# Will this change to a Trainium2 kernel pass its check?

The kernel runs 3 model parts in a row (switch, bloom560, glmedge) on the 8 cores of one Trainium2 chip. It is written with Tile and Bass and kept as a source tree under src/, which a build step joins into one file. The check builds it, runs it in the instruction-level simulator with the race detector on, and compares the outputs with a reference. The source before the change passes.

## The change

~~~diff
--- a/src/bloom560/sections.py
+++ b/src/bloom560/sections.py
@@ -27,9 +27,8 @@
     ):
         glm_front.constants(k)
         def loads():
-            load.load_up(k, (2, 7))
+            load.load_up(k, (2, 5, 6, 7))
             load.load_row_biases(k)
-            load.load_down(k, range(5))
         warm(k, 3, 16)
         attention.attention(k, loads)
 def feed(k):
@@ -40,7 +39,7 @@
         act="ps mv2 shift2 z3 h3t gm2f bm2f hid2 cols r3",
         dve="st2 mv2 shift2 z3 h3t gm2f bm2f junk3 r3 strip3 own3 g3 g3f w3u",
     ):
-        late = load.load_down(k, (5, 6, 7))
+        late = load.load_down(k, range(8))
         gain = glm_load.load_gain(k)
         warm(k, 2, 12)
         ticks = outproj.project(k)
--- a/src/common/exchange.py
+++ b/src/common/exchange.py
@@ -8,11 +8,11 @@
             inc = cc.remote_dma_broadcast_einops(out, in_, remote_sem=sem, local_sem=cc.sems[-1], **pattern)
             cc.wait_inc(sem, inc, acquire=[out])
             cc.wait_inc(cc.sems[-1], k.nc.gpsimd.remote_dma_broadcast_local_sem_inc, acquire_for_writing=[in_], block_collective=True)
-def gather_through_hbm(k, parts):
-    bufs = [k.nc.dram_tensor(f"{out.display_name}_pair", [128, 8, in_.size() // 128], BF, addr_space="Shared") for out, in_ in parts]
-    exchange(k, [(buf[:, :, :], in_) for buf, (_, in_) in zip(bufs, parts)], repeat="R p f -> S p R f")
-    for buf, (out, _) in zip(bufs, parts):
-        k.nc.sync.dma_start(out=out[:].rearrange("p r k t -> p r (k t)"), in_=buf[:, :, :])
+def gather_halves(k, halves):
+    (one, first), (two, second) = halves
+    pair = k.nc.dram_tensor("gathered", [128, *two.shape[1:]], BF, addr_space="Shared")[:, :, :]
+    exchange(k, [(one, first), (pair, second)], repeat="R p f -> S p R f")
+    k.nc.sync.dma_start(out=two, in_=pair)
 def on_rank0(k, work):
     for arm in k.tc.SwitchCoreId([mybir.EngineType.SP], n=128):
         if arm.logical % 8 == 0:
--- a/src/schedule.py
+++ b/src/schedule.py
@@ -1,5 +1,5 @@
 from src.bloom560 import sections as bloom
-from src.common.exchange import blocks_to_rank0, exchange, gather_through_hbm, on_rank0, rows_to_rank0
+from src.common.exchange import blocks_to_rank0, exchange, gather_halves, on_rank0, rows_to_rank0
 from src.glmedge import sections as glm
 from src.switch import sections as switch
 from src.switch.fallback import fallback, read_flag
@@ -16,7 +16,8 @@
         exchange(k, [(a.back_in[:], a.back[:])], rearrange=ROWS, sizes=dict(j=16))
         fallback(k, flag)
         bloom.begin(k)
-        gather_through_hbm(k, [(out, a.z2t[:, c, :, :].rearrange("p k t -> p (k t)")) for c, out in enumerate((a.zall2_0, a.zall2_1))])
+        flat = lambda tile: tile.rearrange("p r k t -> p r (k t)")
+        gather_halves(k, [(flat(out[:]), a.z2t[:, c, :, :].rearrange("p k t -> p (k t)")) for c, out in enumerate((a.zall2_0, a.zall2_1))])
         bloom.attend(k)
         exchange(k, [(a.got2[:], a.mix2[:])], rearrange=HEADS)
         store_y0 = rows_to_rank0(k, a.y0b, None, k.outs[0])
--- a/src/switch/sections.py
+++ b/src/switch/sections.py
@@ -35,7 +35,6 @@
         bloom_load.load_qkv(k, left_out)
         bloom_load.load_vectors(k)
         columns.load_turned(k)
-        bloom_load.load_out_projection(k)
         k.pool.wait(nc.tensor, ident)
         ready, last = {}, {}
         for i in range(4):
@@ -92,7 +91,8 @@
         tail = k.pool(nc.gpsimd.memset(a.hid1[:, :, experts.SLOTS :], 0.0))
         ready = experts.compaction(k)
         k.pe.wait(nc.sync, k.pe.n)
-        bloom_load.load_up(k, (0, 1, 3, 4, 5, 6))
+        bloom_load.load_out_projection(k)
+        bloom_load.load_up(k, (0, 1, 3, 4))
         aside = prepare.alongside(k)
         hid = experts.gate_up(k, ready, aside)
         for _ in aside:
~~~

## Review

The change moves the weight loads for up, down and out projection between sections and sends the first half of one gather straight into its tile. This reads src/bloom560/sections.py: which tiles are live and which loads stand in each section?

~~~text
$ cat -n src/bloom560/sections.py | sed -n '1,70p'
1	from src.bloom560 import attention, front, load, mlp, outproj, prepare
2	from src.common.norm import LN_EXP
3	from src.common.order import finished, section
4	from src.common.warm import warm
5	from src.glmedge import front as glm_front
6	from src.glmedge import load as glm_load
7	from src.glmedge import mlp as glm_mlp
8	from src.switch import combine
9	def begin(k):
10	    with section(
11	        k, "bloom_norm",
12	        pe="ps comb back_in ident z2 zeros",
13	        act="ps y0b mv2 z2t",
14	        dve="y0b st2 mv2 z2 qa2 qb2 v2",
15	    ):
16	        warm(k, 6, 4)
17	        front.norm(k, *combine.combine(k))
18	        finished(k, k.dve, "z2t", "ps")
19	        prepare.pad(k)
20	def attend(k):
21	    with section(
22	        k, "bloom_attention",
23	        pe="ps ident wqkv2 zall2_0 zall2_1 vt2 qa2 qb2 k2 p2 pt2 v2 nat2 zeros",
24	        act="ps bias2 qa2 vt2 v2 s2 negm2 p2 pt2",
25	        dve="ps bias2 qb2 k2 alibi2 negm2 s2 pt2 rec2 nat2 mix2",
26	        pool="strip3",
27	    ):
28	        glm_front.constants(k)
29	        def loads():
30	            load.load_up(k, (2, 7))
31	            load.load_row_biases(k)
32	            load.load_down(k, range(5))
33	        warm(k, 3, 16)
34	        attention.attention(k, loads)
35	def feed(k):
36	    nc = k.nc
37	    with section(
38	        k, "bloom_mlp",
39	        pe="ps zeros ones brow2 ident y0b got2 wo2 z3 h3t hid2 y1b " + " ".join(f"wd2_{i}" for i in range(8)),
40	        act="ps mv2 shift2 z3 h3t gm2f bm2f hid2 cols r3",
41	        dve="st2 mv2 shift2 z3 h3t gm2f bm2f junk3 r3 strip3 own3 g3 g3f w3u",
42	    ):
43	        late = load.load_down(k, (5, 6, 7))
44	        gain = glm_load.load_gain(k)
45	        warm(k, 2, 12)
46	        ticks = outproj.project(k)
47	        k.pe.wait(nc.sync, ticks[1])
48	        loaded = glm_load.load_gate_up(k) | {"g": gain}
49	        ready = outproj.norm(k, ticks)
50	        glm_front.own_rows(k)
51	        gelu = mlp.up(k, ready)
52	        finished(k, k.pe, *(f"wu2_{i}" for i in range(8)))
53	        k.pe.wait(nc.sync, k.pe.n)
54	        glm_load.load_down(k)
55	        nc.scalar.preload_act_table_set(LN_EXP)
56	        glm_mlp.fold(k, loaded, "gate", range(8))
57	        glm_mlp.fold(k, loaded, "up", range(4))
58	        done = mlp.down(k, gelu, late)
59	        glm_front.scale(k, *glm_front.round_rows(k, done))
60	        finished(k, k.dve, "z4", "ps", "w3g")
61	        glm_mlp.fold(k, loaded, "up", range(4, 8))
~~~

The file showed that attend loads up parts 2 and 7 and down parts 0 to 4, and that feed loads down 5 to 7 as late. The names of the loaders' files are still to be seen: which files exist in src?

~~~text
$ wc -l src/*
    1 src/NAME
   47 src/bloom560/attention.py
    4 src/bloom560/config.py
   22 src/bloom560/front.py
   36 src/bloom560/load.py
   35 src/bloom560/mlp.py
   49 src/bloom560/outproj.py
   23 src/bloom560/plan.py
   57 src/bloom560/prepare.py
   34 src/bloom560/qkv.py
   61 src/bloom560/sections.py
  206 src/build.py
   35 src/common/arena.py
   16 src/common/columns.py
   44 src/common/constants.py
   48 src/common/exchange.py
   25 src/common/kernel.py
   16 src/common/norm.py
   32 src/common/order.py
   88 src/common/softmax.py
   21 src/common/stream.py
    4 src/common/warm.py
    3 src/glmedge/config.py
   32 src/glmedge/front.py
   13 src/glmedge/load.py
   66 src/glmedge/mlp.py
   16 src/glmedge/plan.py
   18 src/glmedge/sections.py
   29 src/main.py
   31 src/schedule.py
   31 src/switch/attention.py
   12 src/switch/combine.py
    6 src/switch/config.py
   69 src/switch/experts.py
   48 src/switch/fallback.py
   48 src/switch/front.py
   23 src/switch/load.py
   47 src/switch/outproj.py
   43 src/switch/plan.py
   59 src/switch/qkv.py
   69 src/switch/route.py
  103 src/switch/sections.py
 1670 total
~~~

The section file names load.load_up, load.load_down and load_row_biases of src/bloom560/load.py. This reads that file: on which queue does each load go, and what does each return or wait for?

~~~text
$ cat -n src/bloom560/load.py | sed -n '1,80p'
1	from src.common import columns
2	from src.common.kernel import src
3	def load_qkv(k, zeros):
4	    st, a, ins = k.stream, k.a, k.ins
5	    k.pool.wait(k.nc.sync, zeros)
6	    for i, name in enumerate("qkv"):
7	        w = ins[f"bloom560_w_{name}"]
8	        st.load(a.wraw2, a.wraw2[:, i, :, :], w[0:768, :].rearrange("(p k) c -> p k c", p=128))
9	        st.load(a.wext2, a.wext2[0:42, i, :, :], w[768:1020, :].rearrange("(p k) c -> p k c", p=42))
10	        st.load(a.wext2, a.wext2[42:43, i, 0:4, :], w[1020:1024, :].rearrange("(p k) c -> p k c", p=1))
11	    for ext, name in ((a.gx2, "bloom560_g_a"), (a.bx2, "bloom560_b_a")):
12	        columns.direct(k, ext, name, 6, first=768, rows=42)
13	        st.load(ext, ext[42:43, 0:4], ins[name][1020:1024].rearrange("(p k) -> p k", p=1))
14	def load_vectors(k):
15	    st, a, ins = k.stream, k.a, k.ins
16	    for tile, name in ((a.ga2, "bloom560_g_a"), (a.ba2, "bloom560_b_a")):
17	        columns.direct(k, tile, name, 6)
18	    for tile, name in ((a.gm2, "bloom560_g_m"), (a.bm2, "bloom560_b_m")):
19	        columns.direct(k, tile, name, 8)
20	    st.load(a.slope2, a.slope2[:], src(ins["bloom560_slope"], 0, (0, 128), (1, 2)))
21	def load_out_projection(k):
22	    w = k.ins["bloom560_w_o"][:, :].rearrange("(k p) c -> p k c", p=128)
23	    for i in range(0, 8, 4):
24	        k.stream.load(k.a.wo2, k.a.wo2[:, i : i + 4, :], w[:, i : i + 4, :])
25	def load_up(k, chunks):
26	    w = k.ins["bloom560_w_up"][:, :].rearrange("(p k) f -> p k f", p=128)
27	    for c in chunks:
28	        tile = getattr(k.a, f"wu2_{c}")
29	        k.stream.load(tile, tile[:], w[:, c, :])
30	def load_down(k, chunks):
31	    w = k.ins["bloom560_w_down"][:, :].rearrange("(c k p) f -> c p k f", p=128, k=4)
32	    tiles = {c: getattr(k.a, f"wd2_{c}") for c in chunks}
33	    return {c: k.stream.load(tile, tile[:], w[c, :, :, :]) for c, tile in tiles.items()}
34	def load_row_biases(k):
35	    for i, name in enumerate(("b_o", "b_down")):
36	        k.stream.load(k.a.brow2, k.a.brow2[0:1, i, :], k.ins[f"bloom560_{name}"][:].unsqueeze(0))
~~~

The loaders pass each tile to k.stream.load, one DMA per part, and src/common/stream.py is listed with 21 lines. This reads it: which queue issues the load, what does it signal, and does it wait for earlier use of the tile?

~~~text
$ cat -n src/common/stream.py | sed -n '1,21p'
1	RING = 16
2	class Stream:
3	    def __init__(self, tc):
4	        self.queue = tc.nc.sync
5	        self.ring = [tc.alloc_semaphore(f"load{i}") for i in range(RING)]
6	        self.next, self.counts, self.done = 0, [0] * RING, {}
7	    def reset(self):
8	        self.counts, self.done = [0] * RING, {}
9	    def load(self, tensor, out, in_):
10	        i = self.next
11	        self.next = (i + 1) % RING
12	        sem = self.ring[i]
13	        if self.counts[i]:
14	            self.queue.wait_ge(sem, self.counts[i])
15	        self.queue.dma_start(out=out, in_=in_).then_inc(sem, 16)
16	        self.counts[i] += 16
17	        self.done.setdefault((sem, self.counts[i]), []).append(tensor[:])
18	        return sem, self.counts[i]
19	def landed(engine, *tickets):
20	    for sem, count in tickets:
21	        engine.wait_ge(sem, count)
~~~

Each load goes on the sync queue over a ring of 16 semaphores, and records the tensor in done; the one wait that stream.load itself adds is for the load 16 places earlier in the same section. This reads src/common/order.py: how do section and finished use done?

~~~text
$ cat -n src/common/order.py | sed -n '1,32p'
1	from contextlib import contextmanager
2	class Counter:
3	    def __init__(self, tc, name, engine):
4	        self.sem, self.engine, self.n = tc.alloc_semaphore(name), engine, 0
5	        self.seen = {}
6	    def __call__(self, ins, by=1):
7	        ins.then_inc(self.sem, by)
8	        self.n += by
9	        return self.n
10	    def wait(self, engine, tick):
11	        if tick > self.seen.get(engine, 0):
12	            engine.wait_ge(self.sem, tick)
13	            self.seen[engine] = tick
14	    def reset(self):
15	        self.n, self.seen = 0, {}
16	def finished(k, counter, *names):
17	    k.early.setdefault((counter.sem, counter.n), []).extend(getattr(k.a, x)[:] for x in names)
18	@contextmanager
19	def section(k, name, **uses):
20	    counters = dict(pe=k.pe, act=k.act, dve=k.dve, pool=k.pool)
21	    for c in counters.values():
22	        c.reset()
23	    k.stream.reset()
24	    k.early, done = {}, {}
25	    with k.tc.tile_critical(name=name, done=done):
26	        yield
27	        for which, names in uses.items():
28	            c = counters[which]
29	            assert c.n, (name, which)
30	            done.setdefault((c.sem, c.n), []).extend(getattr(k.a, x)[:] for x in names.split())
31	        for key, tensors in (*k.early.items(), *k.stream.done.items()):
32	            done.setdefault(key, []).extend(tensors)
~~~

A section resets the counters and the counts of the ring and hands Tile a done map in which a load's tensor is paired with its ring count. This reads src/bloom560/plan.py: at which places and beside which neighbours do wu2_5, wu2_6, wo2, wd2_0 to wd2_7, zall2_0 and zall2_1 lie?

~~~text
$ cat -n src/bloom560/plan.py | sed -n '1,23p'
1	from src.common.arena import A0, BF, F32, W0, WD2, WO2, WQ2, WU2, stack
2	PLAN = {
3	    **{f"wd2_{c}": (WD2 + 8192 * c, [4, 1024], BF) for c in range(8)},
4	    **{f"wu2_{c}": (WU2 + 8192 * c, [4096], BF) for c in range(8)},
5	    **stack(WO2, ("wo2", [8, 1024], BF)),
6	    **stack(WQ2, ("wraw2", [3, 6, 128], BF), ("wqkv2", [6, 3, 128], BF), end=A0),
7	    **stack(WU2 + 16_384, ("wext2", [3, 6, 128], BF), end=WU2 + 21_504),
8	    **stack(W0 + 40_960, ("s2", [2, 1024], F32), ("p2", [2, 1024], BF), ("pt2", [2, 1024], BF), end=W0 + 57_344),
9	    **stack(W0 + 57_344, ("alibi2", [2, 1024], F32), end=WU2),
10	    **stack(
11	        A0,
12	        ("y0b", [768], BF), ("z2", [768], BF), ("z2t", [2, 6, 64], BF), ("qa2", [1024], BF), ("qb2", [1024], BF), ("k2", [1024], BF),
13	        ("vt2", [1024], BF), ("v2", [8, 2, 65], BF), ("nat2", [4, 64], BF), end=A0 + 22_016,
14	    ),
15	    **stack(A0 + 22_016, ("zall2_0", [8, 6, 64], BF), ("zall2_1", [8, 6, 64], BF), ("mix2", [8, 128], BF), ("got2", [8, 128], BF)),
16	    **stack(A0 + 22_016, ("hid2", [32, 128], BF), ("h3t", [8, 128], BF), ("z3", [1024], BF)),
17	    **stack(A0 + 38_944, ("y1b", [1024], BF), ("brow2", [2, 1024], BF), end=A0 + 45_088),
18	    **stack(
19	        A0 + 47_136,
20	        ("slope2", [2], BF), ("ga2", [6], BF), ("ba2", [6], BF), ("gx2", [6], BF), ("bx2", [6], BF), ("ga2f", [6], F32), ("gx2f", [6], F32),
21	        ("gm2", [8], BF), ("bm2", [8], BF), ("gm2f", [8], F32), ("bm2f", [8], F32), ("negm2", [16], F32), ("rec2", [8], F32), ("bias2", [4], F32), ("st2", [4, 6], F32), ("mv2", [2], F32), ("shift2", [1], F32), end=A0 + 48_160,
22	    ),
23	}
~~~

zall2_0 starts at A0+22016. Which switch tiles lie on wu2_5 and wu2_6 in src/switch/plan.py?

~~~text
$ cat -n src/switch/plan.py | sed -n '1,43p'
1	from src.common.arena import A0, BF, F32, I32, WD2, WU2, stack
2	from src.switch.config import SLOTS
3	E0 = WD2
4	N0 = WU2 + 37_376
5	PLAN = {
6	    **stack(E0, ("w_e_gate", [6, 1536], BF), ("w_e_up", [6, 1536], BF), ("w_e_down", [12, 768], BF), end=WU2),
7	    **stack(N0, ("w_raw", [3, 6, 192], BF), ("w_qkv", [6, 3, 128], BF), ("wo1", [8, 768], BF), end=WU2 + 65_536),
8	    **stack(WU2 + 28_672, ("xo", [768], BF)),
9	    **stack(WU2 + 30_720, ("bias_a", [1920], BF), ("bias_b", [1408], BF), end=N0),
10	    **stack(A0, ("x1all", [8, 768], BF), ("h1t", [6, 1024], BF)),
11	    **stack(WU2 + 24_576, ("rb1", [1024], F32)),
12	    **stack(A0, ("s1", [2, 1024], F32), ("p1", [2, 1024], BF), ("pt1", [2, 1024], BF), ("nat1", [4, 64], BF)),
13	    **stack(A0 + 24_576, ("qa1", [1024], BF), ("k1", [1024], BF), ("v1", [8, 2, 65], BF), ("qb1", [512], BF), ("mix1", [8, 128], BF), ("got1", [8, 128], BF)),
14	    **stack(
15	        A0 + 35_872,
16	        ("sel", [2, 128], BF), ("comb", [2, 128], BF), ("compact", [2, 256], BF), ("expand", [2, 2, 128], BF),
17	        ("sent_in", [2, 768], BF), ("back_in", [2, 768], BF),
18	    ),
19	    **stack(WU2 + 21_504, ("junk_v", [768], BF), ("junk_s", [768], BF)),
20	    **stack(
21	        A0,
22	        ("h1", [768], BF), ("sent", [2, 768], BF), ("hc", [6, SLOTS], BF), ("hid1", [12, 192], BF), ("eo", [2, 768], BF),
23	        ("back", [2, 768], BF), ("relu1", [2, SLOTS], F32), end=A0 + 22_016,
24	    ),
25	    **stack(
26	        A0 + 48_160,
27	        ("r1", [8], F32), ("r1h", [8], BF), ("r1l", [8], BF), ("negm1", [12], F32), ("rec1", [4], F32), ("rr", [8], F32), ("rhl", [2], BF), end=A0 + 48_640,
28	    ),
29	}
30	FALLBACK = stack(
31	    A0 + 18_912,
32	    ("fh", [768], BF), ("ft", [6, 128], BF), ("facc", [768], F32), ("fw", [2, 6, 128], BF), ("fd", [768], BF), ("frelu", [128], F32),
33	    ("fhid", [128], BF), ("fgate", [1], F32), ("fterm", [2, 768], BF), end=A0 + 35_872,
34	)
35	ROUTE = stack(
36	    WU2 + 61_184,
37	    ("count", [256], F32),
38	    ("pos16", [2, 16], F32),
39	    ("row16", [2], F32),
40	    ("counti", [256], I32),
41	    ("gown", [8], BF), ("gownf", [8], F32), ("gall", [8, 8], BF), ("mown", [8], BF), ("mall", [8, 8], BF), ("mine", [8], BF), ("mexp", [8, 16], BF),
42	    ("rank", [8], F32), ("val", [2, 2], F32), ("nrow", [2], F32), ("nrowb", [2], BF), ("cnt", [64], F32), ("selg", [2, 128], BF), ("ncmax", [12], F32), ("flag", [2], I32), end=WU2 + 65_536,
43	)
~~~

By the printed sizes, w_raw and w_qkv run over wu2_5, and wo1 over wu2_5 and wu2_6. This reads src/common/exchange.py, where gather_halves replaces gather_through_hbm: how does exchange issue its broadcast, which waits does it build, and what guards the final DMA from the shared DRAM buffer?

~~~text
$ cat -n src/common/exchange.py | sed -n '1,48p'
1	from concourse import mybir
2	from concourse.replica_groups import get_cc_xor_peer_info
3	from src.common.arena import BF
4	from src.common.kernel import CORES
5	def exchange(k, parts, **pattern):
6	    with k.tc.collective(replica_groups=CORES, shared_outs=[out for out, _ in parts], sems=len(parts) + 1) as cc:
7	        for (out, in_), sem in zip(parts, cc.sems):
8	            inc = cc.remote_dma_broadcast_einops(out, in_, remote_sem=sem, local_sem=cc.sems[-1], **pattern)
9	            cc.wait_inc(sem, inc, acquire=[out])
10	            cc.wait_inc(cc.sems[-1], k.nc.gpsimd.remote_dma_broadcast_local_sem_inc, acquire_for_writing=[in_], block_collective=True)
11	def gather_through_hbm(k, parts):
12	    bufs = [k.nc.dram_tensor(f"{out.display_name}_pair", [128, 8, in_.size() // 128], BF, addr_space="Shared") for out, in_ in parts]
13	    exchange(k, [(buf[:, :, :], in_) for buf, (_, in_) in zip(bufs, parts)], repeat="R p f -> S p R f")
14	    for buf, (out, _) in zip(bufs, parts):
15	        k.nc.sync.dma_start(out=out[:].rearrange("p r k t -> p r (k t)"), in_=buf[:, :, :])
16	def on_rank0(k, work):
17	    for arm in k.tc.SwitchCoreId([mybir.EngineType.SP], n=128):
18	        if arm.logical % 8 == 0:
19	            work()
20	def to_rank0(k, part, every, place):
21	    tc = k.tc
22	    with tc.collective(replica_groups=CORES, shared_outs=[every], sems=1, stream=part.tensor.name) as cc:
23	        for arm in tc.SwitchCoreId([mybir.EngineType.Pool], n=128):
24	            rank = arm.logical % 8
25	            if rank:
26	                peer = get_cc_xor_peer_info(arm.logical, rank, node_id_4=arm.node_id_4)
27	                route = dict(pid=peer.peer_pid, routing_id=peer.peer_routing_id, dma_engine_mask=peer.peer_dma_mask)
28	                cc.remote_dma(place(rank), part, remote_sem=cc.sems[0], **route)
29	                continue
30	            cc.wait_entry_barrier(synchronizes=[])
31	            masks = [get_cc_xor_peer_info(arm.logical ^ r, r, node_id_4=arm.node_id_4).peer_dma_mask for r in range(1, 8)]
32	            cc.wait_inc(cc.sems[0], sum(mask.bit_count() for mask in masks), acquire=[every])
33	def rows_to_rank0(k, tile, every, out):
34	    sync, n = k.nc.sync, tile.shape[1]
35	    through_hbm = every is None
36	    every = k.nc.dram_tensor(f"{tile.display_name}_all", [8, 128, n], BF) if through_hbm else every
37	    rows = out[:, :].rearrange("(b r j) f -> b j r f", b=4, r=8)
38	    sync.dma_start(out=rows[:, :, 0, :], in_=tile[:])
39	    def store():
40	        for b in range(4):
41	            part = every[1:, 32 * b : 32 * b + 32, :].rearrange("r j f -> j r f") if through_hbm else every[32 * b : 32 * b + 32, 1:, :]
42	            sync.dma_start(out=rows[b, :, 1:, :], in_=part)
43	    to_rank0(k, tile[:], every[:, :, :], (lambda rank: every[rank, :, :]) if through_hbm else (lambda rank: every[:, rank, :]))
44	    return store
45	def blocks_to_rank0(k, tile, every, out):
46	    k.nc.sync.dma_start(out=out[0:16, :], in_=tile[0:16, :])
47	    to_rank0(k, tile[0:16, :], every[:, :], lambda rank: every[16 * rank : 16 * rank + 16, :])
48	    on_rank0(k, lambda: k.nc.sync.dma_start(out=out[16:, :], in_=every[16:, :]))
~~~

Hazards so far: zall2_0 now takes remote writes and shares bytes with facc, fw and fd; wu2_5, wu2_6 and wo2 load later; wd2_0 to wd2_4 load in feed. Which glmedge tiles lie there by src/glmedge/plan.py?

~~~text
$ cat -n src/glmedge/plan.py | sed -n '1,16p'
1	from src.common.arena import A0, BF, F32, WO2, WU2, stack
2	PLAN = {
3	    **stack(WO2, ("w3g", [2, 8, 768], BF), ("w3u", [2, 8, 768], BF), end=A0 + 22_016),
4	    **stack(WU2, ("wd3", [6, 2048], BF)),
5	    **stack(A0 + 22_016, ("part3", [2048], BF), ("parts3", [2048], BF)),
6	    **stack(A0 + 22_016, ("z4", [1024], BF)),
7	    **stack(WU2 + 24_576, ("y2all", [2048], BF), ("y1all", [8, 1024], BF), ("y2b", [2048], BF)),
8	    **stack(A0 + 30_208, ("hid3", [6, 128], BF), ("gate3", [768], F32), ("x4", [8, 128], BF), ("junk3", [512], BF), end=A0 + 38_400),
9	    **stack(A0 + 45_088, ("x4n", [1024], BF)),
10	    **stack(
11	        A0 + 38_400,
12	        ("own3", [128], BF), ("r3", [2], F32), ("g3", [2, 8], BF), ("g3f", [2, 8], F32),
13	        end=A0 + 38_944,
14	    ),
15	    **stack(A0 + 48_160, ("strip3", [240], BF)),
16	}
~~~

The glmedge tiles w3g, from WO2, and wd3, from WU2, load later in feed. The mlp file decides how the late down parts are awaited in feed. This reads src/bloom560/mlp.py: which tickets does down wait for, on which engine, and in what order are wd2 parts used?

~~~text
$ cat -n src/bloom560/mlp.py | sed -n '1,35p'
1	from src.bloom560.config import FT, KT
2	from src.bloom560.outproj import HALVES, row_bias
3	from src.common.columns import turned
4	from src.common.kernel import ACTF
5	def up(k, ready):
6	    nc, a, pe, act, s = k.nc, k.a, k.pe, k.act, k.nc.scalar
7	    ticks = []
8	    for g in range(FT // 4):
9	        bank = a.bank(3 + g % 4)
10	        if g >= 4:
11	            act.wait(nc.tensor, ticks[g - 4])
12	        for m in range(4 * g, 4 * g + 4):
13	            for t in range(KT):
14	                if g == 0:
15	                    ready[t][0].wait(nc.tensor, ready[t][1])
16	                w = getattr(a, f"wu2_{t}")
17	                last = nc.tensor.matmul(bank[:, 128 * (m % 4) : 128 * (m % 4) + 128], w[:, 128 * m : 128 * m + 128], a.h3t[:, t, :], start=t == 0, stop=t == KT - 1)
18	        pe.wait(s, pe(last))
19	        for m in range(4 * g, 4 * g + 4):
20	            last = s.activation(a.hid2[:, m, :], bank[:, 128 * (m % 4) : 128 * (m % 4) + 128], ACTF.Gelu_apprx_tanh, bias=turned(a, "bloom560_b_up", m))
21	        ticks.append(act(last))
22	    return ticks
23	def down(k, ticks, late):
24	    nc, a = k.nc, k.a
25	    done = []
26	    for lo, hi in HALVES:
27	        row_bias(k, 1, lo)
28	        for m in range(FT):
29	            k.act.wait(nc.tensor, ticks[m // 4])
30	            if lo == 0 and m % 4 == 0 and m // 4 in late:
31	                nc.tensor.wait_ge(*late[m // 4])
32	            w = getattr(a, f"wd2_{m // 4}")
33	            last = nc.tensor.matmul(a.ps[:, lo:hi], a.hid2[:, m, :], w[:, m % 4, lo:hi], start=False, stop=m == FT - 1, skip_group_check=True)
34	        done.append(k.pe(last))
35	    return done
~~~

When lo is 0, the down function waits for the ticket of each part that stands in late, and the change puts all eight parts there. This reads src/bloom560/qkv.py: which engine reads zall2_0 and zall2_1?

~~~text
$ cat -n src/bloom560/qkv.py | sed -n '1,34p'
1	from src.bloom560.config import KIN
2	from src.common.arena import BF
3	from src.common.kernel import ACTF, ALU, chain
4	Q, K, V, TURNED = range(4)
5	class Projection:
6	    def __init__(self, k, c, banks):
7	        self.k, self.c, self.banks, self.ticks = k, c, banks, {}
8	    def project(self, m, free=()):
9	        k, a, c, nc, v, s = self.k, self.k.a, self.c, self.k.nc, self.k.nc.vector, self.k.nc.scalar
10	        z = (a.zall2_1 if c else a.zall2_0)[:].rearrange("p r k (b j) -> p k b r j", b=2)
11	        for counter, tick in free:
12	            counter.wait(nc.tensor, tick)
13	        cols, bank, head_a, head_b = slice(512 * c, 512 * c + 512), a.bank(self.banks[m]), slice(0, 64), slice(64, 128)
14	        k.pe.wait(s, k.pe(chain(nc, bank.rearrange("p (b r j) -> p b r j", b=2, r=8), ((a.wqkv2[:, i, m, :], z[:, i, :, :, :]) for i in range(KIN)))))
15	        if m == V:
16	            self.ticks[V] = [(k.act, k.act(s.activation(a.vt2[:, cols], bank, ACTF.Identity, bias=a.bias2[:, 2:3])))]
17	            return
18	        k.pe.wait(v, k.pe.n)
19	        if m == K:
20	            self.ticks[K] = [(k.dve, k.dve(v.tensor_scalar(a.k2[:, cols], bank, a.bias2[:, 1:2], None, op0=ALU.add)))]
21	            return
22	        one = k.act(s.activation(a.qa2[head_a, cols], bank[head_a, :], ACTF.Identity, bias=a.bias2[head_a, 3:4], scale=0.125))
23	        two = k.dve(v.tensor_scalar(a.qb2[head_b, cols], bank[head_b, :], a.bias2[head_b, 0:1], 0.125, op0=ALU.add, op1=ALU.mult))
24	        self.ticks[Q] = [(k.act, one), (k.dve, two)]
25	    def turn(self, free=()):
26	        k, a, c, nc = self.k, self.k.a, self.c, self.k.nc
27	        for counter, tick in (*free, *self.ticks[V]):
28	            counter.wait(nc.tensor, tick)
29	        vt = a.bank(self.banks[TURNED], dtype=BF)[:, 0:512]
30	        for i in range(4):
31	            last = nc.tensor.transpose(vt[:, 128 * i : 128 * i + 128], a.vt2[:, 512 * c + 128 * i : 512 * c + 128 * i + 128], a.ident[:])
32	        k.pe.wait(nc.scalar, k.pe(last))
33	        out = a.v2[:, 4 * c : 4 * c + 4, :, 0:64]
34	        self.ticks[TURNED] = [(k.act, k.act(nc.scalar.copy(out, vt.rearrange("p (i h e) -> p i h e", i=4, h=2))))]
~~~

PE reads zall2_0 and zall2_1 in project. This reads src/bloom560/outproj.py: what do ticks[1] and the waits before w3g cover, now that wo2 arrives from the experts' section?

~~~text
$ cat -n src/bloom560/outproj.py | sed -n '1,49p'
1	from src.bloom560.config import EPS, KT
2	from src.common.arena import BF
3	from src.common.kernel import ACTF, ALU
4	from src.common.warm import warm
5	HALVES = ((0, 512), (512, 1024))
6	def row_bias(k, i, lo, start=False):
7	    return k.nc.tensor.matmul(k.a.ps[:, lo : lo + 512], k.a.ones[0:1, :], k.a.brow2[0:1, i, lo : lo + 512], start=start, stop=False, skip_group_check=True)
8	def project(k):
9	    nc, a = k.nc, k.a
10	    for lo, _ in HALVES:
11	        row_bias(k, 0, lo, start=True)
12	    for lo, hi, at in ((0, 512, 0), (512, 768, 512), (768, 1024, 0)):
13	        nc.tensor.matmul(a.ps[:, lo:hi], a.ident[:], a.y0b[:, at : at + hi - lo], start=False, stop=False, skip_group_check=True)
14	    ticks = []
15	    for lo, hi in HALVES:
16	        for r in range(8):
17	            last = nc.tensor.matmul(a.ps[:, lo:hi], a.got2[:, r, :], a.wo2[:, r, lo:hi], start=False, stop=r == 7, skip_group_check=True)
18	        ticks.append(k.pe(last))
19	    return ticks
20	def norm(k, ticks):
21	    nc, a, pe, v, s, dve, act = k.nc, k.a, k.pe, k.nc.vector, k.nc.scalar, k.dve, k.act
22	    warm(k, 3, 12)
23	    for i, (lo, hi) in enumerate(HALVES):
24	        pe.wait(v, ticks[i])
25	        last = v.bn_stats(out=a.st2[:, i, :], in_=a.ps[:, lo:hi])
26	    dve.wait(v, dve(last))
27	    dve.wait(s, dve(v.bn_aggr(out=a.mv2[:], in_=a.st2[:, 0:2, :])))
28	    act.wait(s, act(s.activation(a.mv2[:, 1:2], a.mv2[:, 1:2], ACTF.Ln, bias=EPS)))
29	    rstd = act(s.activation(a.mv2[:, 1:2], a.mv2[:, 1:2], ACTF.Exp, scale=-0.5))
30	    act.wait(v, rstd)
31	    shift = dve(v.scalar_tensor_tensor(a.shift2[:], a.mv2[:, 0:1], -1.0, a.mv2[:, 1:2], op0=ALU.mult, op1=ALU.mult))
32	    first = dve(v.tensor_scalar(a.z3[:, 0:512], a.ps[:, 0:512], a.mv2[:, 0:1], a.mv2[:, 1:2], op0=ALU.subtract, op1=ALU.mult))
33	    dve.wait(s, shift)
34	    second = act(s.activation(a.z3[:, 512:1024], a.ps[:, 512:1024], ACTF.Identity, bias=a.shift2[:], scale=a.mv2[:, 1:2]))
35	    dve.wait(nc.tensor, first)
36	    act.wait(nc.tensor, second)
37	    ready = {}
38	    for odd, bank, eng in ((0, 2, v), (1, 7, s)):
39	        zt = a.bank(bank, dtype=BF)
40	        for t in range(odd, KT, 2):
41	            last = nc.tensor.transpose(zt[:, 64 * (t - odd) : 64 * (t - odd) + 128], a.z3[:, t::KT], a.ident[:])
42	        pe.wait(eng, pe(last))
43	        for t in range(odd, KT, 2):
44	            tile, out, g, b = zt[:, 64 * (t - odd) : 64 * (t - odd) + 128], a.h3t[:, t, :], a.gm2f[:, t : t + 1], a.bm2f[:, t : t + 1]
45	            if odd:
46	                ready[t] = act, act(s.activation(out, tile, ACTF.Identity, bias=b, scale=g))
47	            else:
48	                ready[t] = dve, dve(v.tensor_scalar(out, tile, g, b, op0=ALU.mult, op1=ALU.add))
49	    return ready
~~~

The encoding of the exact repeat into an SBUF destination stays open. This hands in the forecast: does the changed kernel pass the check?

## Verdict

1. The change sends the first half of z2t straight into zall2_0, loads wo2 in the experts' section, wu2_5 and wu2_6 in attend, and wd2_0 to wd2_4 in feed.
2. zall2_0 starts at A0+22016 and shares bytes with facc, fw, fd, qa1 and k1. The old guard was the local sync DMA. Now collective's shared_outs holds the peers' writes, and wait_inc with acquire holds the reads in Projection.project (qkv.py lines 10 to 14). The early release of z2t (begin, line 18) leaves pad behind; prepare.pad was not read, but the DVE list of begin names no tile at A0+22016.
3. wo2 is read in outproj.py line 17, in feed; its loads belong to the earlier experts' section, which lists them through stream.done. w3g overwrites wo2 only after ticks[1].
4. wu2_5 and wu2_6 overlie w_raw, w_qkv and wo1 of the earlier switch part. They are read in feed's mlp.up, like wu2_2 and wu2_7, over the section edge.
5. All wd2 parts now have tickets, and mlp.py lines 30 and 31 wait on each before its first read.
6. The greatest risk, still open, is the unread encoding of repeat into SBUF; it likely holds. The kernel likely passes.

Forecast: passes.

## The check

~~~text
tile_stack_switch_bloom560_glmedge.py: 40 modules, 1505 lines
Relative error of output 0 in the simulator: 4.050e-03
Relative error of output 1 in the simulator: 6.743e-03
Relative error of output 2 in the simulator: 7.995e-03
1 passed
~~~

## What the pass rests on

The changed kernel passed, with output errors from 4.050e-03 to 7.995e-03, which answers the forecast. Candidates are the acquire on zall2_0 and the tickets of wd2_0 to wd2_4. This asks: how does lib/concourse/bass_interp.py name race and unwritten-read checks?

~~~text
$ grep -rnE 'RaceCondition|SemaphoreRace|potentially conflicting|uninitialized|vector.?clock|happens.?before' lib/concourse/bass_interp.py
(library or docs, not printed)
~~~

This reads the docstring of wait_inc past line 762 of lib/concourse/tile.py, and its body.

~~~text
$ cat -n lib/concourse/tile.py | sed -n '762,822p'
(library or docs, not printed)
~~~

In attend, warm(k, 3, 16) stands ahead of the first read of zall2_0 by PE. This reads src/common/warm.py: what does warm issue on PE, and does it wait for anything?

~~~text
$ cat -n src/common/warm.py | sed -n '1,4p'
1	def warm(k, bank, n):
2	    out = k.a.bank(bank) if isinstance(bank, int) else bank
3	    for _ in range(n):
4	        k.nc.tensor.matmul(out, k.a.zeros[:, 0:128], k.a.zeros[:], start=True, stop=True)
~~~

warm issues matmuls on PE and adds no wait of its own. bass_interp.py showed names alone. This asks where the race detector is described in lib/concourse.

~~~text
$ grep -rnE 'class (RaceCondition|SemaphoreRace|.*RaceDetector|DataRace)|potentially conflicting|race.detector.*(order|clock|time|timing|in flight|remote|peer)|(clock|in flight|remote|peer).*race.detector' lib/concourse
(library or docs, not printed)
~~~

This asks which docs lines tell of the race detector.

~~~text
$ grep -rnE '[Rr]ace detect|RaceCondition|detect_race|potentially conflicting' docs
(library or docs, not printed)
~~~

The greps pointed to race_detector.pyi, where SemaphoreRace derives from RaceCondition. This asks: do the five wd2 loads moved into feed rest on their tickets alone?

The change moved the loads of wd2_0 to wd2_4 from attend into feed, the section in which PE reads them. Tile adds no wait between instructions of one section, so the edge that ordered them before is gone. What orders them now is the ticket in late, on which mlp.down waits in line 31 of src/bloom560/mlp.py before the first read of each part. With tickets for parts 5 to 7 kept, PE reads wd2_0 to wd2_4 with no wait for their DMA, and the race detector should report that unordered pair.

~~~diff
--- a/src/bloom560/sections.py
+++ b/src/bloom560/sections.py
@@ -39,7 +39,7 @@
         act="ps mv2 shift2 z3 h3t gm2f bm2f hid2 cols r3",
         dve="st2 mv2 shift2 z3 h3t gm2f bm2f junk3 r3 strip3 own3 g3 g3f w3u",
     ):
-        late = load.load_down(k, range(8))
+        late = {c: ticket for c, ticket in load.load_down(k, range(8)).items() if c >= 5}
         gain = glm_load.load_gain(k)
         warm(k, 2, 12)
         ticks = outproj.project(k)
~~~

Data race: the build should succeed, and the run should end with a RaceCondition between the DMA that writes wd2_0 and the PE matmul of mlp.down that reads it, likely on several cores.

~~~text
tile_stack_switch_bloom560_glmedge.py: 40 modules, 1505 lines
E   concourse.bass_interp.WorkerRaceCondition: Worker process crashed during simulation: 1 (exit code 1), 2 (exit code 1), 3 (exit code 1), 4 (exit code 1), 5 (exit code 1), 6 (exit code 1), 7 (exit code 1), 8 (exit code 1)
E   Worker 1 raised bass_rust.RaceCondition: Single-core race (core 0)
E   READ(timed_kernel/wd2_0_179) without proper synchronization with prior op WRITE(timed_kernel/wd2_0_179) that updates load0 to 80, but this READ only waited on load0 >= 64. The prior op is SDMA packets on HWDGE queue of SP (qSPDynamicHW) engines 0,1,2,3,4,5,6,7,8,9,10,11,12,13,14,15 (#66 on engine 0).
E   Prior Instruction I-2620 :  SP DMACopy out=[dt.bfloat16@timed_kernel/wd2_0_179_set:[[4096, 128], [1024, 4], [1, 1024]]] in=[dt.bfloat16@bloom560_w_down_set:[[1024, 128], [131072, 4], [1, 1024]]] queue=qSPDynamicHW mode=Copy oob_is_err=True cce_op=AluOpType.bypass single_packet=False ant_dge_precooked=True  update:S[load0]+=16 layer=timed_kernel
E   Current Instruction I-3065 :  PE Matmult out=[dt.float32@ps_set:[[4096, 128], [1, 512]]] in=[dt.bfloat16@timed_kernel/wd2_0_179_set:[[4096, 128], [1, 512]], dt.bfloat16@timed_kernel/hid2_216_set:[[4096, 128], [1, 128]]] start_tensor_calc=False stop_tensor_calc=False tile_size=(128, 128) tile_position=(0, 0)  layer=timed_kernel
E   Prior WRITE AP: PhysicalAccessPattern(ap=[[4096, 128], [1024, 4], [1, 1024]], offset=0, dtype=dt.bfloat16, dynamic_ap_info=None, memref='timed_kernel/wd2_0_179', memsetref='timed_kernel/wd2_0_179_set', shape_register=None, bass_ap=None)
E   Current READ AP: PhysicalAccessPattern(ap=[[4096, 128], [1, 512]], offset=0, dtype=dt.bfloat16, dynamic_ap_info=None, memref='timed_kernel/wd2_0_179', memsetref='timed_kernel/wd2_0_179_set', shape_register=None, bass_ap=None)
E   Shadow view of prior WRITE:1260
E   Shadow view of current READ:1684
E   Prior Instruction Traceback:
E     File "test_sim_stack_switch_bloom560_glmedge.py", line 1161, in test_tile_stack_switch_bloom560_glmedge
E       _rtest()
E     File "test_sim_stack_switch_bloom560_glmedge.py", line 867, in test_tile_stack_switch_bloom560_glmedge
E       _ret = tile_stack_switch_bloom560_glmedge_kernel(tc, ins, outs)
E     File "src/main.py:29, in tile_stack_switch_bloom560_glmedge_kernel
E       schedule__run(k)
E     File "src/schedule.py:24, in schedule__run
E       bloom560_sections__feed(k)
E     File "src/bloom560/sections.py:42, in bloom560_sections__feed
E       late = {c: ticket for c, ticket in bloom560_load__load_down(k, range(8)).items() if c >= 5}
E     File "src/bloom560/load.py:33, in bloom560_load__load_down
E       return {c: k.stream.load(tile, tile[:], w[c, :, :, :]) for c, tile in tiles.items()}
E     File "src/common/stream.py:15, in load
E       self.queue.dma_start(out=out, in_=in_).then_inc(sem, 16)
E   Current Instruction Traceback:
E     File "test_sim_stack_switch_bloom560_glmedge.py", line 1161, in test_tile_stack_switch_bloom560_glmedge
E       _rtest()
E     File "test_sim_stack_switch_bloom560_glmedge.py", line 867, in test_tile_stack_switch_bloom560_glmedge
E       _ret = tile_stack_switch_bloom560_glmedge_kernel(tc, ins, outs)
E     File "src/main.py:29, in tile_stack_switch_bloom560_glmedge_kernel
E       schedule__run(k)
E     File "src/schedule.py:24, in schedule__run
E       bloom560_sections__feed(k)
E     File "src/bloom560/sections.py:57, in bloom560_sections__feed
E       done = bloom560_mlp__down(k, gelu, late)
E     File "src/bloom560/mlp.py:33, in bloom560_mlp__down
E       last = nc.tensor.matmul(a.ps[:, lo:hi], a.hid2[:, m, :], w[:, m % 4, lo:hi], start=False, stop=m == bloom560_config__FT - 1, skip_group_check=True)
E   caused by RuntimeError: in instruction I-3065: OpDebugInfo(OpDebugInfoData { op_name: None, tensorizer_id: None, filename: Some("tile_stack_switch_bloom560_glmedge.py"), lineno: Some(632), bass_funcname: Some("bloom560_mlp__down"), kernel_name: Some("test_tile_stack_switch_bloom560_glmedge:timed_kernel"), 
E   (The other workers' errors are in this exception's `raised`, and on stderr.)
1 failed
~~~

## Why

In src/bloom560/sections.py the change puts the loads of wd2_0 to wd2_4 into feed, the section whose matmuls read them. These loads go out on the sync queue, and mlp.down (src/bloom560/mlp.py, line 31) makes PE wait for each part's ticket in late. The changed kernel passed; with the tickets of parts 0 to 4 taken away, worker 1 raised a RaceCondition: the load of wd2_0 raises load0 to 80, while the PE matmul had waited only for 64. The runs do not isolate parts 1 to 4, nor what orders the direct gather into zall2_0 or the later loads of wo2, wu2_5 and wu2_6.

In these runs, wd2 parts loaded in feed, the section that reads them, held where PE waited for their tickets, and wd2_0 raced without that wait.

Read before the verdict: src/bloom560/sections.py:1-70, src/bloom560/load.py:1-80, src/common/stream.py:1-21, src/common/order.py:1-32, src/bloom560/plan.py:1-23, src/switch/plan.py:1-43, src/common/exchange.py:1-48, src/glmedge/plan.py:1-16, src/bloom560/mlp.py:1-35, src/bloom560/qkv.py:1-34, src/bloom560/outproj.py:1-49.
